# Will this change to a Trainium2 kernel pass its check?

The kernel runs 3 model parts in a row (gemma1b, dsv2, olmo1) on the 8 cores of one Trainium2 chip. It is written with Tile and Bass and kept as a source tree under src/, which a build step joins into one file. The check builds it, runs it in the instruction-level simulator with the race detector on, and compares the outputs with a reference. The source before the change passes.

## The change

~~~diff
--- a/src/schedule.py
+++ b/src/schedule.py
@@ -174,10 +174,10 @@
     d_attend.mix(k, 0, 1, 7)
     finish.rows(k, 0, (4, 5))
     lift_half(k, 1, (4, 5, 0, 1))
-    stream_for_mlp(k, 2)
     k.m["kT free"] = k.m["up done", 2]
     for chunk, free in ((0, k.m["query", 1, 1]), (1, k.m["query", 1, 1]), (2, [k.m["kn", 1, 1], k.m["d_v", 1]])):
         o_inputs.load_keys(k, chunk, free)
+    stream_for_mlp(k, 2)
     d_attend.scores(k, 1, 0, 4)
     d_attend.scores(k, 1, 1, 5)
     d_attend.softmax(k, 1, (4, 5))
@@ -189,17 +189,17 @@
     d_attend.mix(k, 1, 1, 7)
     d_out.w_o(k, 0, 4)
     d_out.residual(k, 0, 4)
-    turn_keys(k, (0, 1), 0)
+    warm(k, 3, 0)
     d_out.send(k, 0, 2)
-    turn_keys(k, (0, 1), 1, 2, 3)
+    turn_keys(k, (0, 1), 0, 1, 2)
     d_out.w_o(k, 1, 5)
     stream_for_mlp(k, 3)
     for chunk in (3, 4, 5):
         o_inputs.load_keys(k, chunk, k.m["d_out", 1] if chunk == 3 else k.m["keys read", chunk - 4])
     d_out.residual(k, 1, 5)
-    turn_keys(k, (6, 7), 4)
+    warm(k, 3, 0)
     d_out.send(k, 1, 2)
-    turn_keys(k, (6, 7), 5)
+    turn_keys(k, (6, 7), 3, 4, 5)
     finish.rows(k, 1, (2, 3))
     o_project.prepare(k)
     d_mlp.zero_rows(k)
~~~

## Review

The change moves stream_for_mlp(k, 2) after three load_keys calls and replaces turn_keys calls by warm calls in src/schedule.py. Where are turn_keys, warm, stream_for_mlp and load_keys defined and called in src?

~~~text
$ grep -rnE 'turn_keys|def warm|warm\(|stream_for_mlp|load_keys|keys read|kT free' src
src/olmo1/inputs.py:3:def load_keys(k, chunk, after):
src/olmo1/keys.py:8:    k.m["keys read", chunk] = t
src/olmo1/keys.py:12:    lane.wait(t, k.m["kT free"])
src/schedule.py:31:    warm(k, 12, 7)
src/schedule.py:78:    warm(k, 8, 5)
src/schedule.py:83:        warm(k, 4, 5)
src/schedule.py:144:def turn_keys(k, banks, *halves):
src/schedule.py:147:def stream_for_mlp(k, part):
src/schedule.py:163:    stream_for_mlp(k, 1)
src/schedule.py:177:    stream_for_mlp(k, 2)
src/schedule.py:178:    k.m["kT free"] = k.m["up done", 2]
src/schedule.py:180:        o_inputs.load_keys(k, chunk, free)
src/schedule.py:192:    turn_keys(k, (0, 1), 0)
src/schedule.py:194:    turn_keys(k, (0, 1), 1, 2, 3)
src/schedule.py:196:    stream_for_mlp(k, 3)
src/schedule.py:198:        o_inputs.load_keys(k, chunk, k.m["d_out", 1] if chunk == 3 else k.m["keys read", chunk - 4])
src/schedule.py:200:    turn_keys(k, (6, 7), 4)
src/schedule.py:202:    turn_keys(k, (6, 7), 5)
src/schedule.py:210:    o_inputs.load_values(k, 2, k.m["keys read", 2])
src/schedule.py:223:    turn_keys(k, (4, 5), 6, 7)
src/schedule.py:224:    o_inputs.load_values(k, 3, k.m["keys read", 3])
src/schedule.py:226:    turn_keys(k, (4, 5), 8, 9)
src/schedule.py:232:    turn_keys(k, (6, 7), 10, 11)
src/schedule.py:234:        o_inputs.load_values(k, part, k.m["keys read", part + 4])
src/schedule.py:279:    stream_for_mlp(k, 0)
src/common/warm.py:2:def warm(k, n, bank):
~~~

The grep put turn_keys at src/schedule.py line 144 and stream_for_mlp at 147, and load_keys in src/olmo1/inputs.py. What do the helper bodies and the surrounding order from line 140 to 215 hold?

~~~text
$ cat -n src/schedule.py | sed -n '138,216p'
138	    lift.keys(k, g, 0, a)
139	    lift.keys(k, g, 1, b)
140	    lift.latent_scales(k, g, c)
141	    lift.values(k, g, d)
142	    lift.scale_keys(k, g, 0, a)
143	    lift.scale_keys(k, g, 1, b)
144	def turn_keys(k, banks, *halves):
145	    for n in halves:
146	        o_keys.turn_half(k, n // 2, n % 2, banks[n % 2], n % 2 == 1)
147	def stream_for_mlp(k, part):
148	    if part == 0:
149	        for k0 in (4, 8):
150	            d_inputs.load_up(k, "gate", k0, k0 + 4, k.m["y", 0])
151	    elif part == 1:
152	        for name, k0 in (("gate", 12), ("up", 0), ("up", 4), ("up", 8), ("up", 12)):
153	            d_inputs.load_up(k, name, k0, k0 + 4, k.m["kvT", 0])
154	    elif part == 2:
155	        d_inputs.load_down(k, range(3), k.m["d_mix", 0])
156	    else:
157	        d_inputs.load_down(k, (3, 4, 5), k.m["xg", 0])
158	def dsv2_attention(k):
159	    project.latents(k, 0, 4)
160	    project.rotate_keys(k, 0, 3)
161	    queries(k, 0, (5, 6, 7))
162	    gemma1b_down(k, 2)
163	    stream_for_mlp(k, 1)
164	    lift_half(k, 0, (4, 5, 2, 3))
165	    d_attend.scores(k, 0, 0, 6)
166	    d_attend.scores(k, 0, 1, 7)
167	    d_attend.softmax(k, 0, (6, 7))
168	    project.latents(k, 1, 4)
169	    project.rotate_keys(k, 1, 3)
170	    queries(k, 1, (5, 0, 1))
171	    d_attend.turn_probs(k, 0, 0, 2)
172	    d_attend.turn_probs(k, 0, 1, 3)
173	    d_attend.mix(k, 0, 0, 6)
174	    d_attend.mix(k, 0, 1, 7)
175	    finish.rows(k, 0, (4, 5))
176	    lift_half(k, 1, (4, 5, 0, 1))
177	    stream_for_mlp(k, 2)
178	    k.m["kT free"] = k.m["up done", 2]
179	    for chunk, free in ((0, k.m["query", 1, 1]), (1, k.m["query", 1, 1]), (2, [k.m["kn", 1, 1], k.m["d_v", 1]])):
180	        o_inputs.load_keys(k, chunk, free)
181	    d_attend.scores(k, 1, 0, 4)
182	    d_attend.scores(k, 1, 1, 5)
183	    d_attend.softmax(k, 1, (4, 5))
184	    finish.start(k, 2, 0)
185	    finish.end(k, 2, 1)
186	    d_attend.turn_probs(k, 1, 0, 2)
187	    d_attend.turn_probs(k, 1, 1, 3)
188	    d_attend.mix(k, 1, 0, 6)
189	    d_attend.mix(k, 1, 1, 7)
190	    d_out.w_o(k, 0, 4)
191	    d_out.residual(k, 0, 4)
192	    turn_keys(k, (0, 1), 0)
193	    d_out.send(k, 0, 2)
194	    turn_keys(k, (0, 1), 1, 2, 3)
195	    d_out.w_o(k, 1, 5)
196	    stream_for_mlp(k, 3)
197	    for chunk in (3, 4, 5):
198	        o_inputs.load_keys(k, chunk, k.m["d_out", 1] if chunk == 3 else k.m["keys read", chunk - 4])
199	    d_out.residual(k, 1, 5)
200	    turn_keys(k, (6, 7), 4)
201	    d_out.send(k, 1, 2)
202	    turn_keys(k, (6, 7), 5)
203	    finish.rows(k, 1, (2, 3))
204	    o_project.prepare(k)
205	    d_mlp.zero_rows(k)
206	def stream_for_olmo1(k):
207	    for i in range(3):
208	        for k0 in (0, 8):
209	            o_inputs.load_projection(k, i, k0, k0 + 8, ())
210	    o_inputs.load_values(k, 2, k.m["keys read", 2])
211	def dsv2_mlp_and_olmo1(k):
212	    up = lambda g, j: d_mlp.up_tile(k, g, j, UP[j % 2])
213	    def down(g, *quads, banks=(0, 1, 2, 3)):
214	        for n in quads:
215	            d_mlp.down(k, g, n // 2, n % 2, banks[n], n % 2 == 1)
216	    act_tables.use(k, "silu")
~~~

The grep listed "keys read" and the wait on "kT free" in src/olmo1/keys.py at lines 8 and 12. What does the turning of keys read, write and wait for?

~~~text
$ cat -n src/olmo1/keys.py | sed -n '1,50p'
1	from src.common.ops import act_copy, copy, turn
2	from src.olmo1.config import CHUNK, PLACES
3	def turn_half(k, chunk, part, bank, on_act):
4	    sb = k.sb
5	    k.pe.wait(k.m["keys", chunk], k.banks.free[bank])
6	    for i in range(8):
7	        t = turn(k, k.banks.turn(bank, 128, 128, 128 * i), sb["o_keys"][:, chunk % PLACES, 8 * part + i, :], k.c["ident"], mark=i == 7)
8	    k.m["keys read", chunk] = t
9	    pair = CHUNK * chunk + 8 * part
10	    out, src = sb["o_kT"][:, pair : pair + 8, :].rearrange("p a s -> p (a s)"), k.banks.turn(bank, 128, 1024)
11	    lane = k.act if on_act else k.dve
12	    lane.wait(t, k.m["kT free"])
13	    e = k.banks.free[bank] = act_copy(k, out, src) if on_act else copy(k.dve, out, src)
14	    k.m.setdefault("o_kT", []).append(e)
~~~

The grep listed load_keys in src/olmo1/inputs.py at line 3. Into which slot does it load, and what does it wait for?

~~~text
$ cat -n src/olmo1/inputs.py | sed -n '1,50p'
1	from src.common.stream import tiles
2	from src.olmo1.config import CHUNK, PLACES
3	def load_keys(k, chunk, after):
4	    h, b = divmod(CHUNK * chunk, 48)
5	    k.m["keys", chunk] = k.stream.load(k.sb["o_keys"][:, chunk % PLACES], k.ins["olmo1_k_past"][b : b + CHUNK, h, :, :].rearrange("b s e -> s b e"), after)
6	def load_projection(k, i, k0, k1, after):
7	    out, name = k.sb["o_w"][:, k0:k1, 256 * i : 256 * i + 256], "qkv"[i]
8	    k.m.setdefault(("o_w", i), []).append(k.stream.load(out, tiles(k.ins[f"olmo1_w_{name}"], k0, k1), after))
9	def load_values(k, part, after):
10	    h, b = divmod(CHUNK * part, 48)
11	    out = k.sb["o_v0"][:, CHUNK * part : CHUNK * part + CHUNK, :] if part < 4 else k.sb[f"o_v{part - 3}"][:]
12	    k.m.setdefault("o_v", []).append(k.stream.load(out, k.ins["olmo1_v_past"][b : b + CHUNK, h, :, :].rearrange("b s e -> s b e"), after))
13	def load_wo(k, after):
14	    k.m["o_wo"] = k.stream.load(k.sb["o_wo"][:], tiles(k.ins["olmo1_w_o"], 0, 16), after)
~~~

turn_half stores "keys read" for a chunk from its latest half only (src/olmo1/keys.py line 8), and line 198 lets the load of chunk 5 wait on "keys read", 1, which in the new order covers half 2 but not half 3. What are PLACES and CHUNK, and where is o_keys placed?

~~~text
$ grep -rnE 'PLACES|CHUNK|o_keys|o_kT' src
src/olmo1/config.py:3:CHUNK, PLACES = 16, 4
src/olmo1/inputs.py:2:from src.olmo1.config import CHUNK, PLACES
src/olmo1/inputs.py:4:    h, b = divmod(CHUNK * chunk, 48)
src/olmo1/inputs.py:5:    k.m["keys", chunk] = k.stream.load(k.sb["o_keys"][:, chunk % PLACES], k.ins["olmo1_k_past"][b : b + CHUNK, h, :, :].rearrange("b s e -> s b e"), after)
src/olmo1/inputs.py:10:    h, b = divmod(CHUNK * part, 48)
src/olmo1/inputs.py:11:    out = k.sb["o_v0"][:, CHUNK * part : CHUNK * part + CHUNK, :] if part < 4 else k.sb[f"o_v{part - 3}"][:]
src/olmo1/inputs.py:12:    k.m.setdefault("o_v", []).append(k.stream.load(out, k.ins["olmo1_v_past"][b : b + CHUNK, h, :, :].rearrange("b s e -> s b e"), after))
src/olmo1/plan.py:4:    row("B", 0, ("o_kT", [128, 96, 128], BF), ("o_w", [128, 16, 768], BF))
src/olmo1/plan.py:6:    row("C", 0, ("o_keys", [128, 4, 16, 128], BF))
src/olmo1/attend.py:5:    k.pe.wait(k.m["o_q"], k.m["o_kT"], k.banks.free[bank] if first == 0 else None)
src/olmo1/attend.py:7:        k.m["o_S"] = mm(k, k.banks.acc(bank, 128, 1, pair), k.sb["o_kT"][:, pair, :], k.sb["o_q"][:, pair : pair + 1], True, True, mark=pair == last - 1)
src/olmo1/keys.py:2:from src.olmo1.config import CHUNK, PLACES
src/olmo1/keys.py:7:        t = turn(k, k.banks.turn(bank, 128, 128, 128 * i), sb["o_keys"][:, chunk % PLACES, 8 * part + i, :], k.c["ident"], mark=i == 7)
src/olmo1/keys.py:9:    pair = CHUNK * chunk + 8 * part
src/olmo1/keys.py:10:    out, src = sb["o_kT"][:, pair : pair + 8, :].rearrange("p a s -> p (a s)"), k.banks.turn(bank, 128, 1024)
src/olmo1/keys.py:14:    k.m.setdefault("o_kT", []).append(e)
src/schedule.py:11:from src.olmo1 import keys as o_keys
src/schedule.py:146:        o_keys.turn_half(k, n // 2, n % 2, banks[n % 2], n % 2 == 1)
~~~

Lines 3 to 5 of src/olmo1/inputs.py hand the wait to k.stream.load. How does the stream choose its queue, place its wait and count its semaphore?

~~~text
$ cat -n src/common/stream.py | sed -n '1,60p'
1	from src.common.lanes import Mark
2	def tiles(dram, k0, k1, p=128):
3	    return dram[p * k0 : p * k1, :].rearrange("(k p) c -> p k c", p=p)
4	class Stream:
5	    def __init__(self, k, depth=16):
6	        self.k, self.depth, self.count = k, depth, 0
7	        self.ring = [k.tc.alloc_semaphore(f"stream{i}") for i in range(depth)]
8	    def load(self, out, in_, after=()):
9	        sp = self.k.sp
10	        sp.wait(after)
11	        turn, slot = divmod(self.count, self.depth)
12	        self.count += 1
13	        if turn:
14	            sp.wait(Mark(self.ring[slot], 16 * turn))
15	        sp.eng.dma_start(out=out, in_=in_).then_inc(self.ring[slot], 16)
16	        return Mark(self.ring[slot], 16 * (turn + 1))
~~~

PLACES is 4, so chunk 5 loads into place 1 of o_keys, the place of chunk 1, and the ring of src/common/stream.py adds only waits on older loads. The schedule names "d_out", "d_mix", "xg", "query", "kn" and "d_v" as marks for loads, and "up done", 2 as "kT free". On which lines of src are these marks set and read?

~~~text
$ grep -rnE '"(d_out|d_mix|xg|query|kn|d_v|up done)"' src
src/gemma1b/mlp.py:26:    k.m["up done", g] = t
src/schedule.py:155:        d_inputs.load_down(k, range(3), k.m["d_mix", 0])
src/schedule.py:157:        d_inputs.load_down(k, (3, 4, 5), k.m["xg", 0])
src/schedule.py:178:    k.m["kT free"] = k.m["up done", 2]
src/schedule.py:179:    for chunk, free in ((0, k.m["query", 1, 1]), (1, k.m["query", 1, 1]), (2, [k.m["kn", 1, 1], k.m["d_v", 1]])):
src/schedule.py:198:        o_inputs.load_keys(k, chunk, k.m["d_out", 1] if chunk == 3 else k.m["keys read", chunk - 4])
src/dsv2/mlp.py:6:    k.pe.wait(k.m["d_pad"], k.m[w], k.m["xg", h], k.banks.free[bank])
src/dsv2/project.py:34:    k.m["query", g, part] = k.banks.free[bank] = e
src/dsv2/project.py:49:    k.m["q_rot", g] = _rotate(k, k.sb["q_rot"][:, _cols(g)], k.sb["q_raw"][:, _cols(g)], k.m["query", g, 2], bank, g, k.c["swap64"])
src/dsv2/plan.py:14:        ("k_rot", [128, 256], BF), ("kn", [128, 2, 256], BF), ("fold", [128, 384], F32))
src/dsv2/plan.py:18:        ("d_probT0", [128, 2, 128], BF), ("d_v", [128, 2, 256], BF), ("d_mix0", [128, 8, 2, 128], BF))
src/dsv2/lift.py:29:    out = k.sb["kn"][:, h, 128 * g : 128 * g + 128]
src/dsv2/lift.py:30:    k.m["kn", g, h] = k.banks.free[bank] = tt(k.dve, out, k.banks.acc(bank, 128, 128), k.sb[f"lat_r{g}"][:], ALU.mult)
src/dsv2/lift.py:37:    k.m["d_v", g] = k.banks.free[bank] = activate(k, k.sb["d_v"][:, g, :], k.banks.acc(bank, 128, 256), ACT.Copy, scale=k.sb[f"lat_rows{g}"][:])
src/dsv2/attend.py:6:    k.pe.wait([(k.m["kn", i, h], k.m["k_rot", i]) for i in range(g + 1)], k.m["query", g, h], k.m["q_rot", g], k.banks.free[bank])
src/dsv2/attend.py:8:    mm(k, s, sb["qn"][:, h, q], sb["kn"][:, h, 0:keys], True, False)
src/dsv2/attend.py:26:    k.pe.wait(k.m["d_probT", g, h], [k.m["d_v", i] for i in range(g + 1)], k.banks.free[bank])
src/dsv2/attend.py:28:        t = mm(k, out, sb["d_v"][:, b, 128 * h : 128 * h + 128], sb[f"d_probT{g}"][:, h, 128 * b : 128 * b + 128], b == 0, b == g, mark=b == g)
src/dsv2/attend.py:29:    k.act.wait(t, k.m["d_mix", 0].read if g else None)
src/dsv2/attend.py:32:        k.m["d_mix", g] = k.exchange.gather(sb[f"d_mix{g}"][:], sb["d_mix_src"][:], "R p h t -> S p R h t", after=[e, k.m["y0b", 2] if g else None])
src/dsv2/out.py:10:    k.pe.wait(k.m["d_mix", g], k.m["loaded", "d_wo"], k.banks.free[bank])
src/dsv2/out.py:13:            k.m["d_out", g] = mm(k, k.banks.acc(bank, 128, 128, 128 * m), sb["d_wo"][:, j, 128 * m : 128 * m + 128],
src/dsv2/out.py:18:    dve.wait(k.m["d_out", g], k.m["gains"])
src/dsv2/out.py:35:    k.m["xg", g] = k.exchange.gather(sb[f"xg{g}"].bitcast(I32)[:], sb["xg_src"].bitcast(I32)[:, g, :], "R p c -> S p R c", after=[a, k.m["xg_src", g], *before])
src/dsv2/out.py:39:    k.dve.wait(k.m["xg", g])
~~~

The grep pointed to src/dsv2/out.py lines 13 to 39 for "d_out" and "xg". Which PE instructions lie in w_o, residual and send, and what do they wait for?

~~~text
$ cat -n src/dsv2/out.py | sed -n '1,60p'
1	import concourse.bass as bass
2	from src.common.kit import ALU, F32, I32, X
3	from src.common.norms import over_tokens, squares
4	from src.common.ops import copy, mm, ts, tt
5	from src.dsv2.config import EPS, YT
6	def _cols(g):
7	    return slice(128 * g, 128 * g + 128)
8	def w_o(k, g, bank):
9	    sb = k.sb
10	    k.pe.wait(k.m["d_mix", g], k.m["loaded", "d_wo"], k.banks.free[bank])
11	    for m in (0, 1):
12	        for j in range(16):
13	            k.m["d_out", g] = mm(k, k.banks.acc(bank, 128, 128, 128 * m), sb["d_wo"][:, j, 128 * m : 128 * m + 128],
14	                                 sb[f"d_mix{g}"][:, j // 2, j % 2, :], j == 0, j == 15, mark=j == 15)
15	def residual(k, g, bank):
16	    sb, dve = k.sb, k.dve
17	    shape = lambda a: a.rearrange("p (r o t) -> p r o t", r=8, o=1)
18	    dve.wait(k.m["d_out", g], k.m["gains"])
19	    for m in (0, 1):
20	        x = sb[f"yr{g}"][:, :, bass.ds((k.dve_pid * 2 + m) % YT, 1), :]
21	        a = tt(dve, shape(sb["x2"][:, m, _cols(g)]), shape(k.banks.acc(bank, 128, 128, 128 * m)), x, ALU.add)
22	    k.banks.free[bank] = k.m["x2", g] = a
23	    dve.wait(a)
24	    e = tt(dve, sb["xg_src"][:, g, 0:256].rearrange("p (m t) -> p m t", m=2), sb["x2"][:, :, _cols(g)], over_tokens(k.g["d_m"], 128), ALU.mult)
25	    k.m["xg_src", g] = e
26	    k.m["x2_sq", g] = squares(k, sb["x2"][:, :, _cols(g)], a, sb["x2_sq"][:, :, _cols(g)])
27	def send(k, g, bank):
28	    sb = k.sb
29	    k.pe.wait(k.m["x2_sq", g], k.m["ones"], k.banks.free[bank])
30	    for m in (0, 1):
31	        t = mm(k, k.banks.acc(bank, 128, 1), sb["x2_sq"][:, m, _cols(g)], sb["ones"][:, 0:1], m == 0, m == 1, mark=m == 1)
32	    k.dve.wait(t)
33	    a = k.banks.free[bank] = copy(k.dve, sb["xg_src"].bitcast(F32)[:, g, 128:129], k.banks.acc(bank, 128, 1))
34	    before = [k.m["y0b", 2]] if g else []
35	    k.m["xg", g] = k.exchange.gather(sb[f"xg{g}"].bitcast(I32)[:], sb["xg_src"].bitcast(I32)[:, g, :], "R p c -> S p R c", after=[a, k.m["xg_src", g], *before])
36	def token_scales(k, g, bank):
37	    sb = k.sb
38	    total, scale = sb.tiny(f"x2_total{g}", [128, 1], F32), sb.tiny(f"x2_scale{g}", [128, 1], F32)
39	    k.dve.wait(k.m["xg", g])
40	    parts = sb[f"xg{g}"].bitcast(F32)[:, :, 128:129].rearrange("p r c -> p c r")
41	    a = k.dve.done(k.nc.vector.tensor_reduce(out=total[:], in_=parts, axis=X, op=ALU.add))
42	    k.dve.wait(a)
43	    a = ts(k.dve, total[:], total[:], 1.0 / 2048, ALU.mult, EPS, ALU.add)
44	    k.pool.wait(a, k.pool.last)
45	    a = tt(k.pool, scale[:], total[:], sb["minus_half"][:], ALU.pow)
46	    k.pe.wait(a, k.m["ident_f"], k.banks.free[bank])
47	    t = mm(k, k.banks.acc(bank, 128, 128), scale[:].to_broadcast([128, 128]), sb["ident_f"][:], True, True, mark=True)
48	    k.dve.wait(t)
49	    k.m["r2", g] = k.banks.free[bank] = copy(k.dve, sb["r2"][:, _cols(g)], k.banks.acc(bank, 128, 128))
~~~

Lines 4 and 6 of src/olmo1/plan.py place o_kT in row "B" and o_keys at offset 0 of row "C". Which tiles does src/dsv2/plan.py put in the same rows?

~~~text
$ cat -n src/dsv2/plan.py | sed -n '1,50p'
1	from src.common.kit import BF, F32
2	from src.dsv2.config import FF, GROUPS, PAD
3	def place(k):
4	    row = k.sb.row
5	    row("C", 0, ("d_wq", [128, 9, 384], BF), ("d_wkv", [128, 9, 192], BF), ("d_lift", [128, 4, 512], BF), ("d_wo", [128, 16, 256], BF),
6	        ("d_down", [128, 6, 2048], BF))
7	    row("C", 27264, ("d_wq_raw", [128, 16, 384], BF), ("d_wkv_raw", [128, 16, 192], BF))
8	    row("A", 0, ("d_gate", [128, 16 * FF + PAD], BF), ("d_up", [128, 16 * FF + PAD], BF))
9	    at = row("D", 43712, *((f"yr{h}", [128, 8, 11, 16], BF) for h in (0, 1)),
10	             *((f"kvT{h}", [128, 512], BF) for h in (0, 1)), *((f"kv_src{h}", [128, 64], BF) for h in (0, 1)),
11	             *((f"k_raw{h}", [128, 128], BF) for h in (0, 1)))
12	    at = row("D", at, ("qn", [128, 2, 256], BF), ("q_raw", [128, 256], BF), ("q_rot", [128, 256], BF), ("d_t1", [128, 128], F32),
13	        ("d_t2", [128, 128], F32), ("d_cosT", [128, 256], BF), ("d_sinT", [128, 256], BF), ("d_mix_src", [128, 2, 128], BF),
14	        ("k_rot", [128, 256], BF), ("kn", [128, 2, 256], BF), ("fold", [128, 384], F32))
15	    assert k.sb.at["fold"] == 58304 and at <= 60096
16	    row("D", 60096, ("x2", [128, 2, 256], F32))
17	    row("D", 0, ("lat_sq0", [128, 4, 128], BF), ("lat_r0", [128, 128], F32), ("d_prob0", [128, 2, 128], F32), ("d_probn0", [128, 2, 128], BF),
18	        ("d_probT0", [128, 2, 128], BF), ("d_v", [128, 2, 256], BF), ("d_mix0", [128, 8, 2, 128], BF))
19	    row("D", 8704, ("lat_sq1", [128, 4, 128], BF), ("lat_r1", [128, 128], F32), ("d_probn1", [128, 2, 256], BF), ("d_probT1", [128, 2, 256], BF))
20	    row("D", 13312, ("d_mix1", [128, 8, 2, 128], BF))
21	    row("D", 17408, ("xg1", [128, 8, 258], BF), ("d_prob1", [128, 2, 256], F32))
22	    row("D", 27136, ("xg0", [128, 8, 258], BF), ("xg_src", [128, 2, 258], BF))
23	    row("D", 12288, ("x2_sq", [128, 2, 256], BF))
24	    row("D", 0, ("r2", [128, 256], F32), ("d_a", [128, 6, 128], BF))
25	    row("D", 3584, ("y1_tok", [128, 2, 256], BF), *((f"d_hid{g}", [128, 6, n], BF) for g, (_, n) in enumerate(GROUPS)), ("y1b", [128, 2, 256], BF))
26	    row("D", 8704, *((f"d_y_src{g}", [128, 8, 2, n], BF) for g, (_, n) in enumerate(GROUPS)))
27	    for g, place_ in enumerate((58560, 43712, 32768)):
28	        row("D", place_, (f"d_y_dst{g}", [128, 8, 2, GROUPS[g][1]], BF))
29	    row("B", 24576, ("y1_all0", [128, 8, 256], BF), ("y1_all1", [128, 8, 256], BF))
~~~

The move puts the loads of chunks 0 to 2 ahead of load_down for range(3) on the stream. The plans start o_keys, and also the run of d_wq, d_wkv, d_lift and d_wo, at offset 0 of row "C", so the earlier loads of chunks 0 to 2 fall on weights of dsv2, without the d_mix 0 wait of load_down standing ahead on the stream. When does src/dsv2/project.py last read d_wq and d_wkv, and does "query", 1, 1 cover it?

~~~text
$ cat -n src/dsv2/project.py | sed -n '1,60p'
1	import concourse.bass as bass
2	from src.common.kit import ALU, F32
3	from src.common.ops import mm, tt
4	from src.dsv2.config import YT
5	def y_of(k, g):
6	    return k.sb[f"yr{g}"][:, :, 0:9, :]
7	def r_of(k, g):
8	    return k.sb[f"yr{g}"].bitcast(F32)[:].rearrange("p r a b -> p r (a b)")[:, :, 72:88]
9	def latents(k, g, bank):
10	    sb, out, y = k.sb, k.banks.acc(bank, 128, 192), y_of(k, g)
11	    k.pe.wait(k.m["yr", g], k.m["d_wkv"], k.banks.free[bank])
12	    for kt in range(YT):
13	        mm(k, out[:, 0:64], sb["d_wkv"][:, kt, 0:128], y[:, bass.ds(k.pe_parity * 4, 4), kt, :], kt == 0, kt == YT - 1)
14	    for kt in range(YT):
15	        t = mm(k, out[:, 64:192], sb["d_wkv"][:, kt, 64:192], y[:, :, kt, :], kt == 0, kt == YT - 1, mark=kt == YT - 1)
16	    k.dve.wait(t, k.m["yr", g])
17	    quarter = lambda a: a.rearrange("p (a b) -> p a b", a=4)
18	    e = tt(k.dve, quarter(sb[f"kv_src{g}"][:]), quarter(out[:, 0:64]), r_of(k, g)[:, bass.ds(k.dve_pid % 2 * 4, 4), :], ALU.mult)
19	    k.m["kvT", g] = k.exchange.gather(sb[f"kvT{g}"][:].rearrange("p (r t) -> p r t", r=8), sb[f"kv_src{g}"][:], "R p t -> S p R t", after=[e])
20	    every = lambda a: a.rearrange("p (a b) -> p a b", a=8)
21	    k.m["k_raw", g] = k.banks.free[bank] = tt(k.dve, every(sb[f"k_raw{g}"][64:128, :]), every(out[64:128, 64:192]), r_of(k, g)[64:128], ALU.mult)
22	def _cols(g):
23	    return slice(128 * g, 128 * g + 128)
24	def query_tile(k, g, part, bank):
25	    sb = k.sb
26	    k.pe.wait(k.m["yr", g], k.m["d_wq"], k.banks.free[bank])
27	    for kt in range(YT):
28	        t = mm(k, k.banks.acc(bank, 128, 128), sb["d_wq"][:, kt, 128 * part : 128 * part + 128], y_of(k, g)[:, :, kt, :],
29	               kt == 0, kt == YT - 1, mark=kt == YT - 1)
30	    k.dve.wait(t, k.m["yr", g])
31	    out = sb["q_raw"][:, _cols(g)] if part == 2 else sb["qn"][:, part, _cols(g)]
32	    by_core = lambda a: a.rearrange("p (a b) -> p a b", a=8)
33	    e = tt(k.dve, by_core(out), by_core(k.banks.acc(bank, 128, 128)), r_of(k, g), ALU.mult)
34	    k.m["query", g, part] = k.banks.free[bank] = e
35	def _rotate(k, out, raw, ready, bank, g, swap, twice=None):
36	    sb, dve, acc = k.sb, k.dve, k.banks.acc(bank, 128, 256)
37	    k.pe.wait(ready, k.m["consts"], k.banks.free[bank])
38	    t = mm(k, acc[:, 0:128], swap, raw, True, True, mark=twice is None)
39	    if twice is not None:
40	        t = mm(k, acc[:, 128:256], twice, raw, True, True, mark=True)
41	        raw = acc[:, 128:256]
42	    dve.wait(t, k.m["d_tables"], k.m.get("d_t free"))
43	    tt(dve, sb["d_t1"][:], raw, sb["d_cosT"][:, _cols(g)], ALU.mult)
44	    b = k.banks.free[bank] = tt(dve, sb["d_t2"][:], acc[:, 0:128], sb["d_sinT"][:, _cols(g)], ALU.mult)
45	    dve.wait(b)
46	    k.m["d_t free"] = tt(dve, out, sb["d_t1"][:], sb["d_t2"][:], ALU.add)
47	    return k.m["d_t free"]
48	def rotate_queries(k, g, bank):
49	    k.m["q_rot", g] = _rotate(k, k.sb["q_rot"][:, _cols(g)], k.sb["q_raw"][:, _cols(g)], k.m["query", g, 2], bank, g, k.c["swap64"])
50	def rotate_keys(k, g, bank):
51	    rows = slice(64, 128)
52	    raw = k.sb[f"k_raw{g}"][rows, :]
53	    k.m["k_rot", g] = _rotate(k, k.sb["k_rot"][:, _cols(g)], raw, k.m["k_raw", g], bank, g, k.c["swap_twice"][rows, :], k.c["twice"][rows, :])
~~~

The helper queries of src/schedule.py, called at line 170, stands before line 138. In what order does it issue the query parts and the rotation, and with which banks?

~~~text
$ cat -n src/schedule.py | sed -n '90,144p'
90	    d_inputs.load_tiles(k, "w_q", 4, 16)
91	    d_inputs.load_tiles(k, "w_lift", 0, 4)
92	    d_inputs.load_tiles(k, "w_o", 0, 16)
93	    d_inputs.pad(k, done)
94	    d_inputs.load_up(k, "gate", 0, 4, done)
95	UP = ((0, 2), (1, 3))
96	def gemma1b_down(k, g, banks=(0, 1, 2)):
97	    for c in range(3):
98	        mlp.down_part(k, g, c, banks[c], c == 1)
99	def gemma1b_mlp(k):
100	    up = lambda g, j: mlp.up_tile(k, g, j, UP[j % 2])
101	    late = lambda j: mlp.late_tile(k, 2, j, UP[j % 2])
102	    for j in range(7):
103	        up(0, j)
104	        for i in {1: (0, 1), 2: (2, 3), 3: (4, 5), 4: (6, 7), 5: (8,)}.get(j, ()):
105	            fold.fold_tile(k, "wkv", i)
106	    for j in range(7):
107	        up(1, j)
108	        if j > 3:
109	            fold.fold_tile(k, "wq", j - 4)
110	    act_tables.use(k, "exp")
111	    for n, bank in enumerate((4, 5, 6, 7, 4, 5)):
112	        mlp.down_part(k, n // 3, n % 3, bank, n % 3 == 1)
113	        fold.fold_tile(k, "wq", n + 3)
114	    late(0), late(1)
115	    fold.fold_lift(k)
116	    d_inputs.zero_down(k, k.m["folded"])
117	    late(2)
118	    finish.start(k, 0, 7)
119	    late(3)
120	    finish.end(k, 0, 4)
121	    late(4)
122	    finish.send(k, 0, 5)
123	    finish.start(k, 1, 6)
124	    late(5)
125	    finish.end(k, 1, 7)
126	    late(6)
127	    finish.send(k, 1, 4)
128	    act_tables.use(k, "gelu")
129	    mlp.late_act(k, 2)
130	    act_tables.use(k, "exp")
131	def queries(k, g, banks):
132	    for part, bank in zip((2, 0, 1), banks):
133	        project.query_tile(k, g, part, bank)
134	    project.rotate_queries(k, g, banks[0])
135	def lift_half(k, g, banks):
136	    a, b, c, d = banks
137	    lift.latent_squares(k, g)
138	    lift.keys(k, g, 0, a)
139	    lift.keys(k, g, 1, b)
140	    lift.latent_scales(k, g, c)
141	    lift.values(k, g, d)
142	    lift.scale_keys(k, g, 0, a)
143	    lift.scale_keys(k, g, 1, b)
144	def turn_keys(k, banks, *halves):
~~~

Lines 29 to 37 of src/dsv2/lift.py set kn and d_v. When are d_lift and the lift products last read, and do "kn", 1, 1 and "d_v", 1 cover these reads?

~~~text
$ cat -n src/dsv2/lift.py | sed -n '1,40p'
1	from src.common.kit import ACT, ALU, F32
2	from src.common.norms import column_sums
3	from src.common.ops import activate, mm, rsqrt, tt
4	def _latents(k, g, j):
5	    return k.sb[f"kvT{g}"][:, 128 * j : 128 * j + 128]
6	def latent_squares(k, g):
7	    k.m["lat_sq", g] = []
8	    for j in range(4):
9	        out, x = k.sb[f"lat_sq{g}"][:, j, :], _latents(k, g, j)
10	        lane = (k.act, k.dve)[j % 2]
11	        lane.wait(k.m["kvT", g])
12	        k.m["lat_sq", g].append(tt(lane, out, x, x, ALU.mult) if j % 2 else activate(k, out, x, ACT.Square))
13	def keys(k, g, h, bank):
14	    w = k.sb["d_lift"][:].rearrange("p k (h c) -> p k h c", h=2)
15	    k.pe.wait(k.m["kvT", g], k.m["d_lift"], k.banks.free[bank])
16	    for j in range(4):
17	        k.m["lifted", g, h] = mm(k, k.banks.acc(bank, 128, 128), w[:, j, h, 0:128], _latents(k, g, j), j == 0, j == 3, mark=j == 3)
18	def latent_scales(k, g, bank):
19	    sb, sq = k.sb, k.sb[f"lat_sq{g}"]
20	    rows, scale = sb.tiny(f"lat_rows{g}", [128, 1], F32), sb[f"lat_r{g}"]
21	    sums, _ = column_sums(k, bank, [sq[:, j, :] for j in range(4)], sb["over512"][:], [k.m["lat_sq", g], k.m["over512"]])
22	    for j in range(4):
23	        v = mm(k, k.banks.acc(bank, 128, 1, 128), sq[:, j, :], sb["over512"][:, 0:1], j == 0, j == 3, mark=j == 3)
24	    k.act.wait(v, k.m["eps"])
25	    k.m["lat_r", g] = rsqrt(k, scale[:], scale[:], sums, 1.0, sb["eps"][:])
26	    k.m["lat_rows", g] = k.banks.free[bank] = rsqrt(k, rows[:], rows[:], k.banks.acc(bank, 128, 1, 128), 1.0, sb["eps"][:])
27	def scale_keys(k, g, h, bank):
28	    k.dve.wait(k.m["lifted", g, h], k.m["lat_r", g])
29	    out = k.sb["kn"][:, h, 128 * g : 128 * g + 128]
30	    k.m["kn", g, h] = k.banks.free[bank] = tt(k.dve, out, k.banks.acc(bank, 128, 128), k.sb[f"lat_r{g}"][:], ALU.mult)
31	def values(k, g, bank):
32	    w = k.sb["d_lift"][:].rearrange("p k (h c) -> p k h c", h=2)
33	    k.pe.wait(k.m["kvT", g], k.m["d_lift"], k.banks.free[bank])
34	    for j in range(4):
35	        t = mm(k, k.banks.acc(bank, 128, 256), _latents(k, g, j), w[:, j, :, 128:256], j == 0, j == 3, mark=j == 3)
36	    k.act.wait(t, k.m["lat_rows", g])
37	    k.m["d_v", g] = k.banks.free[bank] = activate(k, k.sb["d_v"][:, g, :], k.banks.acc(bank, 128, 256), ACT.Copy, scale=k.sb[f"lat_rows{g}"][:])
~~~

src/dsv2/project.py lines 9 to 34 and lift.py lines 13 to 37 show the last reads of d_wq, d_wkv and d_lift covered by "query", 1, 1, "kn", 1, 1 and "d_v", 1. What does the check report for the changed kernel?

## Verdict

1. The change sends chunks 0 to 2 ahead of load_down(range(3)) on sp and moves half 3 behind w_o(1), the loads of chunks 3 to 5, residual(1), warm and send(1).
2. Earlier loads: d_mix 0 no longer stands ahead. Chunks 0 and 1 cover d_wq and part of d_wkv; PE reads them in latents(1), then query parts 2, 0, 1, so "query", 1, 1 closes both. Chunk 2 reaches d_lift; "kn", 1, 1 and "d_v", 1 follow its last products. This point is closed.
3. Queue order: the moved loads wait on work issued earlier, and half 2 precedes the load of chunk 5. No cycle was found.
4. Place 1: PLACES is 4, so chunk 5 overwrites chunk 1. Line 198 takes "keys read", 1, which keys.py line 8 overwrites per half. Before, it was the mark of half 3, the last reader. Now, at the load, it is the mark of half 2.
5. Half 3 reads place 1 later on PE. Its waits are keys 1 and free[7]; send waits on x2_sq. None waits for chunk 5, and the load waits for nothing from half 3. Ring waits concern older loads.
6. This risk weighs most: the DMA write and the transpose reads are unordered, so a data race is likely reported. How the detector classes SBUF races was not read and stays open.

Forecast: data race.

## The check

~~~text
tile_stack_gemma1b_dsv2_olmo1.py: 42 modules, 1596 lines
E   concourse.bass_interp.WorkerRaceCondition: Worker process crashed during simulation: 1 (exit code 1), 2 (exit code 1), 3 (exit code 1), 4 (exit code 1), 5 (exit code 1), 6 (exit code 1), 7 (exit code 1), 8 (exit code 1)
E   Worker 1 raised bass_rust.RaceCondition: Single-core race (core 0)
E   WRITE(timed_kernel/o_keys_219) without proper synchronization with prior op READ(timed_kernel/o_keys_219) which is PE instruction #1206, but this WRITE is only synchronized with PE instructions through #1198. The current op is SDMA packets on HWDGE queue of SP (qSPDynamicHW) engines 0,1,2,3,4,5,6,7,8,9,10,11,12,13,14,15 (#46 on engine 0).
E   Prior Instruction I-2498 :  PE Matmult out=[dt.bfloat16@bank7_set+256:[[1024, 128], [1, 128]]] in=[dt.bfloat16@timed_kernel/tables_247_set:[[768, 128], [1, 128]], dt.bfloat16@timed_kernel/o_keys_219_set+3328:[[8192, 128], [1, 128]]] start_tensor_calc=True stop_tensor_calc=True is_transpose=True tile_size=(128, 128) tile_position=(0, 0)  layer=timed_kernel
E   Current Instruction I-2477 :  SP DMACopy wait:S[stream14]>=32 out=[dt.bfloat16@timed_kernel/o_keys_219_set+2048:[[8192, 128], [128, 16], [1, 128]]] in=[dt.bfloat16@olmo1_k_past_set+1064960:[[128, 128], [32768, 16], [1, 128]]] queue=qSPDynamicHW mode=Copy oob_is_err=True cce_op=AluOpType.bypass single_packet=False ant_dge_precooked=True  update:S[stream14]+=16 layer=timed_kernel
E   Prior READ AP: PhysicalAccessPattern(ap=[[8192, 128], [1, 128]], offset=3328, dtype=dt.bfloat16, dynamic_ap_info=None, memref='timed_kernel/o_keys_219', memsetref='timed_kernel/o_keys_219_set', shape_register=None, bass_ap=None)
E   Current WRITE AP: PhysicalAccessPattern(ap=[[8192, 128], [128, 16], [1, 128]], offset=2048, dtype=dt.bfloat16, dynamic_ap_info=None, memref='timed_kernel/o_keys_219', memsetref='timed_kernel/o_keys_219_set', shape_register=None, bass_ap=None)
E   Shadow view of prior READ:953
E   Shadow view of current WRITE:1237
E   Prior Instruction Traceback:
E     File "test_sim_stack_gemma1b_dsv2_olmo1.py", line 1161, in test_tile_stack_gemma1b_dsv2_olmo1
E       _rtest()
E     File "test_sim_stack_gemma1b_dsv2_olmo1.py", line 867, in test_tile_stack_gemma1b_dsv2_olmo1
E       _ret = tile_stack_gemma1b_dsv2_olmo1_kernel(tc, ins, outs)
E     File "src/main.py:25, in tile_stack_gemma1b_dsv2_olmo1_kernel
E       schedule__run(k)
E     File "src/schedule.py:280, in schedule__run
E       schedule__dsv2_attention(k)
E     File "src/schedule.py:202, in schedule__dsv2_attention
E       schedule__turn_keys(k, (6, 7), 3, 4, 5)
E     File "src/schedule.py:146, in schedule__turn_keys
E       olmo1_keys__turn_half(k, n // 2, n % 2, banks[n % 2], n % 2 == 1)
E     File "src/olmo1/keys.py:7, in olmo1_keys__turn_half
E       t = common_ops__turn(k, k.banks.turn(bank, 128, 128, 128 * i), sb["o_keys"][:, chunk % olmo1_config__PLACES, 8 * part + i, :], k.c["ident"], mark=i == 7)
E     File "src/common/ops.py:6, in common_ops__turn
E       inst = k.nc.tensor.transpose(out, in_, ident)
E   Current Instruction Traceback:
E     File "test_sim_stack_gemma1b_dsv2_olmo1.py", line 1161, in test_tile_stack_gemma1b_dsv2_olmo1
E       _rtest()
E     File "test_sim_stack_gemma1b_dsv2_olmo1.py", line 867, in test_tile_stack_gemma1b_dsv2_olmo1
E       _ret = tile_stack_gemma1b_dsv2_olmo1_kernel(tc, ins, outs)
E     File "src/main.py:25, in tile_stack_gemma1b_dsv2_olmo1_kernel
E       schedule__run(k)
E     File "src/schedule.py:280, in schedule__run
E       schedule__dsv2_attention(k)
E     File "src/schedule.py:198, in schedule__dsv2_attention
E       olmo1_inputs__load_keys(k, chunk, k.m["d_out", 1] if chunk == 3 else k.m["keys read", chunk - 4])
E     File "src/olmo1/inputs.py:5, in olmo1_inputs__load_keys
E       k.m["keys", chunk] = k.stream.load(k.sb["o_keys"][:, chunk % olmo1_config__PLACES], k.ins["olmo1_k_past"][b : b + olmo1_config__CHUNK, h, :, :].rearrange("b s e -> s b e"), after)
E     File "src/common/stream.py:15, in load
E       sp.eng.dma_start(out=out, in_=in_).then_inc(self.ring[slot], 16)
E   caused by RuntimeError: in instruction I-2477: OpDebugInfo(OpDebugInfoData { op_name: None, tensorizer_id: None, filename: Some("tile_stack_gemma1b_dsv2_olmo1.py"), lineno: Some(144), bass_funcname: Some("common_stream__Stream.load"), kernel_name: Some("test_tile_stack_gemma1b_dsv2_olmo1:timed_kernel"), 
E   (The other workers' errors are in this exception's `raised`, and on stderr.)
1 failed
~~~

## Finding the cause

The run confirmed the race that was weighed most: the write of chunk 5 from line 198 is synchronized through PE #1198, before the read #1206 of half 3 from line 202. Which work and loads follow dsv2_attention, and when is chunk 5 first needed, if its load moves behind half 3?

~~~text
$ cat -n src/schedule.py | sed -n '190,269p'
190	    d_out.w_o(k, 0, 4)
191	    d_out.residual(k, 0, 4)
192	    warm(k, 3, 0)
193	    d_out.send(k, 0, 2)
194	    turn_keys(k, (0, 1), 0, 1, 2)
195	    d_out.w_o(k, 1, 5)
196	    stream_for_mlp(k, 3)
197	    for chunk in (3, 4, 5):
198	        o_inputs.load_keys(k, chunk, k.m["d_out", 1] if chunk == 3 else k.m["keys read", chunk - 4])
199	    d_out.residual(k, 1, 5)
200	    warm(k, 3, 0)
201	    d_out.send(k, 1, 2)
202	    turn_keys(k, (6, 7), 3, 4, 5)
203	    finish.rows(k, 1, (2, 3))
204	    o_project.prepare(k)
205	    d_mlp.zero_rows(k)
206	def stream_for_olmo1(k):
207	    for i in range(3):
208	        for k0 in (0, 8):
209	            o_inputs.load_projection(k, i, k0, k0 + 8, ())
210	    o_inputs.load_values(k, 2, k.m["keys read", 2])
211	def dsv2_mlp_and_olmo1(k):
212	    up = lambda g, j: d_mlp.up_tile(k, g, j, UP[j % 2])
213	    def down(g, *quads, banks=(0, 1, 2, 3)):
214	        for n in quads:
215	            d_mlp.down(k, g, n // 2, n % 2, banks[n], n % 2 == 1)
216	    act_tables.use(k, "silu")
217	    d_out.token_scales(k, 0, 5)
218	    for j in range(6):
219	        up(0, j)
220	    d_mlp.act(k, 0)
221	    up(1, 0)
222	    down(0, 0, 1, 2, 3, banks=(4, 5, 6, 7))
223	    turn_keys(k, (4, 5), 6, 7)
224	    o_inputs.load_values(k, 3, k.m["keys read", 3])
225	    up(1, 1)
226	    turn_keys(k, (4, 5), 8, 9)
227	    up(1, 2)
228	    d_mlp.finish(k, 0, 6)
229	    o_project.send(k)
230	    finish.rows(k, 2, (4, 5))
231	    up(1, 3)
232	    turn_keys(k, (6, 7), 10, 11)
233	    for part in (0, 1):
234	        o_inputs.load_values(k, part, k.m["keys read", part + 4])
235	    o_inputs.load_wo(k, k.m["y1b", 0])
236	    up(1, 4)
237	    up(1, 5)
238	    d_out.token_scales(k, 1, 4)
239	    d_mlp.act(k, 1)
240	    act_tables.use(k, "exp")
241	    up(2, 0)
242	    o_project.center(k, 4)
243	    down(1, 0, 1)
244	    for i in range(3):
245	        o_project.project(k, i, 5)
246	    o_project.token_scales(k, 4)
247	    down(1, 2, 3)
248	    o_inputs.load_values(k, 4, k.m["y0_rows", 2].read)
249	    o_inputs.load_values(k, 5, k.m["d_y", 1].read)
250	    o_project.rotate(k, 4, 5)
251	    up(2, 1)
252	    o_attend.scores(k, 0, 96, 4)
253	    up(2, 2)
254	    o_attend.turn_scores(k, 4, 5, 6)
255	    up(2, 3)
256	    o_attend.softmax(k, 5, 6)
257	    d_mlp.finish(k, 1, 7)
258	    up(2, 4)
259	    o_attend.turn_probs(k, 5, 6)
260	    o_attend.mix(k, 0, 96, 4)
261	    up(2, 5)
262	    act_tables.use(k, "silu")
263	    d_mlp.act(k, 2)
264	    rows.rows(k, 0, 7)
265	    down(2, 0, 1)
266	    o_out.w_o(k, 4)
267	    down(2, 2)
268	    o_out.rows(k, 5)
269	    down(2, 3)
~~~

Lines 206 to 234 show that chunk 5 is first turned as halves 10 and 11 at line 232, behind the new place of its load, and that values part 1 waits on "keys read", 5. If the load of chunk 5 is issued after line 202, with "keys read", 1 then set by half 3, does the check pass?

The message names a stream write to o_keys, issued at src/schedule.py line 198, against the PE transpose that half 3 reads from the same tensor at line 202: read #1206, write ordered only through #1198. PLACES is 4, so chunk 5 goes to place 1, which chunk 1 holds. keys.py line 8 stores "keys read" once per half under the chunk's name, and stream.load takes the mark that stands there when it is called. The changed line 194 ends at half 2, so the load of chunk 5 at line 198 took half 2's mark. Half 3, the last reader of chunk 1, comes only at line 202, and nothing orders it with that write. The move of half 3 from line 194 to line 202 set it off.

~~~diff
--- a/src/schedule.py
+++ b/src/schedule.py
@@ -194,12 +194,13 @@
     turn_keys(k, (0, 1), 0, 1, 2)
     d_out.w_o(k, 1, 5)
     stream_for_mlp(k, 3)
-    for chunk in (3, 4, 5):
+    for chunk in (3, 4):
         o_inputs.load_keys(k, chunk, k.m["d_out", 1] if chunk == 3 else k.m["keys read", chunk - 4])
     d_out.residual(k, 1, 5)
     warm(k, 3, 0)
     d_out.send(k, 1, 2)
     turn_keys(k, (6, 7), 3, 4, 5)
+    o_inputs.load_keys(k, 5, k.m["keys read", 1])
     finish.rows(k, 1, (2, 3))
     o_project.prepare(k)
     d_mlp.zero_rows(k)
~~~

The check likely passes. The load of chunk 5 takes the mark of half 3, so place 1 is overwritten after its last read, and the warm products, the new order of halves and the earlier loads stay. The stream likely does not block, as half 3 does not wait for chunk 5.

~~~text
tile_stack_gemma1b_dsv2_olmo1.py: 42 modules, 1597 lines
Relative error of output 0 in the simulator: 4.993e-03
Relative error of output 1 in the simulator: 6.619e-03
Relative error of output 2 in the simulator: 7.564e-03
1 passed
~~~

The fix was run again with one part left out at a time (lines of the changed kernel):
- src/schedule.py:197: needed; without it: E   concourse.bass_interp.WorkerRaceCondition: Worker process crashed during simulation: 1 (exit code 1), 2 (exit code 1), 3 (exit code 1), 4 (exit code 1), 5 (exit code 1), 6 (exit code 1), 7 (exit c
- src/schedule.py:203: needed; without it: E   KeyError: ('keys', 5)

## Why

In src/olmo1/keys.py line 8, turn_half stores "keys read" under the chunk's name, once per half. PLACES is 4, so chunk 5 is loaded into the place of o_keys that held chunk 1. In the change, line 198 of src/schedule.py issued that load on the SP queue after half 2 and before half 3. Its mark was half 2's; the load of chunk 3 ahead of it waited for "d_out", 1, and neither covers half 3. The RaceCondition names this write, synchronized with PE through #1198, against half 3's transpose, read #1206. With the load behind line 202 the check passed; with the line 197 edit left out it ended in WorkerRaceCondition, whose printed part names no tile.

In these runs the load of chunk 5 raced when issued with "keys read", 1 as half 2 had set it, and held when issued with that mark as half 3 had set it.

Read before the verdict: src/schedule.py:138-216, src/olmo1/keys.py:1-50, src/olmo1/inputs.py:1-50, src/common/stream.py:1-60, src/dsv2/out.py:1-60, src/dsv2/plan.py:1-50, src/dsv2/project.py:1-60, src/schedule.py:90-144, src/dsv2/lift.py:1-40.
